# Will this change to a Trainium2 kernel pass its check?

The kernel runs 3 model parts in a row (internvit, dcn, santa) on the 8 cores of one Trainium2 chip. It is written with Tile and Bass and kept as a source tree under src/, which a build step joins into one file. The check builds it, runs it in the instruction-level simulator with the race detector on, and compares the outputs with a reference. The source before the change passes.

## The change

~~~diff
--- a/src/common/rows.py
+++ b/src/common/rows.py
@@ -75,11 +75,11 @@
             for c in range(chunks):
                 turn(env, ps[64 * d : 64 * d + 64, c, :], src[:, c, :])
         return ps[:].rearrange("p c d -> p (c d)")
-    def store(self, env, out, cuts):
+    def store(self, env, out, cuts, slots=slice(None)):
         for first, n, row in cuts:
             to = out[row : row + CORES * n, :].rearrange("(q d i) f -> d i q f", d=2, i=n)
             for i in blocks(n):
                 for d in (0, 1):
                     at = 64 * d + first
-                    env.nc.sync.dma_start(out=to[d][i], in_=env.sb[self.name][at + i.start : at + i.stop, :, :])
+                    env.nc.sync.dma_start(out=to[d][i, slots], in_=env.sb[self.name][at + i.start : at + i.stop, slots, :])
 
--- a/src/dcn/flow.py
+++ b/src/dcn/flow.py
@@ -10,19 +10,22 @@
     env.exchange.scatter(sb["dcn_hid1r"][:], sb["dcn_hid1"][:])
     first.cross(env, ring)
     env.exchange.scatter(sb["dcn_x1r"][:], sb["dcn_x1"][:])
+    back.finish_second(env)
     y0 = results.FirstHalfOfY0(env)
-    for q in range(3):
+    for q in (0, 1):
         y0.turn()
         y0.copy(q)
     return y0
-def tokens(env):
+def tokens(env, y0):
     ring, norm = env.banks.ring("dcn"), Norm(env, env.banks.ring("dcn_small"))
     env.stream.enter("dcn_deep2", depth=8, behind="third left")
     rest.deep2(env, ring)
     env.stream.enter("dcn_cross1", depth=8, upto="sa_wdown_4")
+    results.rows_of_y0s_second_half(env)
+    y0.store((0, 1))
     rest.cross1(env, ring, norm)
     deep = rest.deep3(env, ring, {0: [norm.statistics, norm.gain]})
     norm.inverse(MINE)
     norm.scale(MINE)
-    return norm, deep, back.total_second(env)
+    return norm, deep
 
--- a/src/internvit/back.py
+++ b/src/internvit/back.py
@@ -29,9 +29,7 @@
     env.exchange.gather(env.sb["dcn_xT"][:], env.sb["iv_yT0"][:], "R p c t -> S p R c t")
     mlp.down(env, 1, banks)
     send_part(env, 1)
-    warm.keep(env, banks[2], 2, env.sb["iv_hid1_0"][:])
-def total_second(env):
-    return finish.total(env, 1, env.banks.ring("y0_1"))
-def finish_second(env, ps):
-    finish.scale(env, 1, ps)
+    warm.keep(env, banks[2], 5, env.sb["iv_hid1_0"][:])
+def finish_second(env):
+    finish.scale(env, 1, finish.total(env, 1, env.banks.ring("y0_1")))
 
--- a/src/internvit/front.py
+++ b/src/internvit/front.py
@@ -88,7 +88,7 @@
     send_mix(env, 1)
     warm.keep(env, env.banks.ids("iv_warm")[0], 6, env.sb["iv_mixT"][:, 0])
     fold.bias(env, units)
-    warm.keep(env, env.banks.ids("iv_warm")[0], 9, env.sb["iv_mixT"][:, 0])
+    warm.keep(env, env.banks.ids("iv_warm")[0], 13, env.sb["iv_mixT"][:, 0])
     for step in folds:
         step()
 
--- a/src/internvit/plan.py
+++ b/src/internvit/plan.py
@@ -11,8 +11,8 @@
     "iv_mlp": (0, 1, 2, 3, 4, 5),
     "iv_small": (6, 7),
     "iv_second": (6, 7, 4),
-    "y0_0": (6, 7, 0, 1),
-    "y0_1": (0,),
+    "y0_0": (6, 4, 0, 1),
+    "y0_1": (7,),
 }
 def halves(name, shape, dtype, first, last):
     return [Buf(f"{name}{b}", shape, dtype, first[b], last[b]) for b in (0, 1)]
@@ -47,11 +47,11 @@
             Buf(f"iv_k{h}", [128, 1024], BF16, "load", "iv_proj0"),
             Buf(f"iv_max{h}", [128, 4, 65], BF16, "load", "iv_proj0"),
         ]
-    proj, up, down, finish = (("iv_proj0", "iv_proj1"), ("iv_up0", "iv_up1"), ("iv_down0", "iv_down1"), ("iv_finish0", "iv_finish1"))
+    proj, up, down, finish = (("iv_proj0", "iv_proj1"), ("iv_up0", "iv_up1"), ("iv_down0", "iv_down1"), ("iv_finish0", "dcn_first"))
     normed = ("iv_proj0", "iv_down0")
     out += halves("iv_mixr", [128, 8, 64], BF16, ("iv_values", "iv_values"), ("iv_proj0", "iv_up0"))
     out += halves("iv_xb", [128, 8, 64], F32, ("iv_attend0", "iv_attend0"), normed)
-    out += halves("iv_xbb", [128, 8, 64], F32, ("iv_attend0", "iv_attend0"), ("iv_finish0", "sa_norm"))
+    out += halves("iv_xbb", [128, 8, 64], F32, ("iv_attend0", "iv_attend0"), ("iv_finish0", "dcn_first"))
     out += halves("iv_x1", [128, 8, 64], BF16, proj, normed)
     out += halves("iv_c", [128, 8, 64], BF16, proj, normed)
     out += halves("iv_sq", [128, 8, 64], BF16, proj, normed)
@@ -62,6 +62,6 @@
         out += [Buf(f"iv_hid{b}_{m}", [128, 512], BF16, up[b], down[b]) for b in (0, 1)]
     out += halves("iv_part", [128, 8, 8, 64], BF16, down, ("iv_up1", "dcn_deep2"))
     out += halves("iv_recv", [128, 8, 512], BF16, ("iv_proj1", "iv_up1"), finish)
-    out += [Buf("iv_yT0", [128, 8, 64], BF16, "iv_finish0", "dcn_deep2"), Buf("iv_yT1", [128, 8, 64], BF16, "sa_norm", "sa_norm")]
+    out += [Buf("iv_yT0", [128, 8, 64], BF16, "iv_finish0", "dcn_deep2"), Buf("iv_yT1", [128, 8, 64], BF16, "dcn_first", "dcn_cross1")]
     return out
 
--- a/src/results.py
+++ b/src/results.py
@@ -6,7 +6,7 @@
 Y0 = (PairedRows("y0_0", 1024), PairedRows("y0_1", 1024))
 Y1, Y2 = SplitRows("y1", 1024), (Rows("y2", 0, 512), Rows("y2", 64, 512))
 def buffers():
-    out = [Y0[0].landing("dcn_first", "sa_finish"), Y0[1].landing("sa_norm", "sa_finish"), Y0[1].own("sa_norm", "sa_up")]
+    out = [Y0[0].landing("dcn_first", "sa_finish"), Y0[1].landing("dcn_deep2", "sa_finish"), Y0[1].own("dcn_deep2", "sa_norm")]
     for rows in (Y1, Y2[0]):
         out += [rows.landing("sa_norm", "sa_finish"), rows.own("sa_norm", "sa_finish")]
     return out
@@ -21,11 +21,12 @@
         self.turned.append(Y0[0].turn(self.env, self.ring, [xT[:, 2 * q + d] for d in (0, 1)]))
     def copy(self, q):
         self.env.nc.scalar.copy(self.env.sb["y0_0"][:, q, :], self.turned[q])
-    def store(self, after):
+    def store(self, slots):
         for _, rank in arms(self.env.tc, (ENG.SP,)):
             if rank == 0:
-                self.env.nc.sync.keepalive_nop([self.env.nc.sync.lower_ap(self.env.sb[n][:]) for n in after])
-                Y0[0].store(self.env, self.env.outs[0], CUTS[0])
+                if 0 in slots:
+                    Y0[1].store(self.env, self.env.outs[0], CUTS[1])
+                Y0[0].store(self.env, self.env.outs[0], CUTS[0], slice(slots[0], slots[-1] + 1))
 def clear_y2(env):
     for yT in ("sa_yT0", "sa_yT1"):
         env.nc.gpsimd.memset(env.sb[yT][:, :, PAIR:], 0.0)
@@ -36,14 +37,14 @@
 def send_y1(env, y1):
     env.nc.vector.tensor_copy(Y1.slots(env)[0], y1)
     send(env, Y1)
-def turn_second_half_of_y0(env):
+def rows_of_y0s_second_half(env):
     copy_twice(env, Y0[1], Y0[1].turn(env, env.banks.ring("y0_1"), [env.sb["iv_yT1"]]), env.nc.scalar.copy)
+    send(env, Y0[1])
 def send(env, rows):
     env.exchange.send_to_zero(rows.slots(env), rows.whole(env), rows.mine(env))
-def store_rows(env):
+def store_y1(env):
     for _, rank in arms(env.tc, (ENG.SP,)):
         if rank == 0:
-            Y0[1].store(env, env.outs[0], CUTS[1])
             Y1.store(env, env.outs[1], CUTS[0])
 def send_y2(env, half):
     rows = Y2[half]
--- a/src/santa/flow.py
+++ b/src/santa/flow.py
@@ -4,7 +4,7 @@
 from src.internvit import back
 from src.santa import finish, mlp, norm
 from src.santa.config import MINE, OTHERS
-def tokens(env, y0, dcn, deep, total):
+def tokens(env, y0, dcn, deep):
     norm.prepare(env)
     halves = [(slice(4 * g, 4 * g + 4), ps) for g, ps in enumerate(deep)]
     for chunks, ps in halves:
@@ -13,26 +13,28 @@
     env.exchange.gather(env.sb["sa_hall"][:], env.sb["sa_x"][:], "R p c t -> S p R c t")
     env.stream.enter("sa_norm", depth=8, after=["sa_hall"])
     statistics = norm.Statistics(env, env.banks.ring("sa_small"))
+    y0.turn()
     statistics.mean()
-    back.finish_second(env, total)
     y0.turn()
     statistics.variance()
     statistics.send()
-    y0.copy(3)
-    results.turn_second_half_of_y0(env)
+    spread = norm.Spread(env)
     for others in OTHERS:
         dcn.inverse(others)
+    for i, others in enumerate(OTHERS):
         dcn.scale(others)
         for chunks, ps in halves:
             dcn.join(others, chunks, ps)
+        if i == 0:
+            spread.combine()
+    y0.copy(2)
+    y0.copy(3)
+    y0.store((2, 3))
     results.clear_y2(env)
-    y0.store(["sa_hall"])
-def perceptron(env):
+    return spread
+def perceptron(env, spread):
     sb, banks = env.sb, env.banks.ids("sa_up")
-    results.send(env, results.Y0[1])
     warm.keep(env, env.banks.ids("sa_warm")[0], 10, sb["sa_wup_0"][:, 0, 0:512])
-    spread = norm.Spread(env)
-    spread.combine()
     env.tables.use(GELU)
     first = mlp.FirstUnits(env, banks[:3])
     spread.spread(env.banks.ring("sa_spread"))
@@ -40,7 +42,7 @@
     first.finish()
     results.send_y1(env, y1)
     mlp.up(env, banks[3:] + banks[:3], range(3, 8))
-    results.store_rows(env)
+    results.store_y1(env)
     for half in (0, 1):
         mlp.down(env, half, env.banks.ids("sa_down"))
         env.exchange.scatter(sb[f"sa_recv{half}"][:], sb[f"sa_part{half}"][:].rearrange("p s n t -> p s (n t)"))
--- a/src/schedule.py
+++ b/src/schedule.py
@@ -20,7 +20,7 @@
 from src.santa import plan as sa_plan
 from src.santa import weights as sa_weights
 STAGES = ["load", "iv_norm", "iv_values", "iv_attend0", "iv_proj0", "iv_proj1", "iv_up0", "iv_down0"]
-STAGES += ["iv_up1", "iv_finish0", "iv_down1", "dcn_first", "dcn_deep2", "dcn_cross1", "dcn_deep3", "iv_finish1", "dcn_join"]
+STAGES += ["iv_up1", "iv_finish0", "iv_down1", "dcn_first", "dcn_deep2", "dcn_cross1", "dcn_deep3", "dcn_join"]
 STAGES += ["sa_norm", "sa_up", "sa_down", "sa_finish"]
 def run(tc, ins, outs):
     with ExitStack() as stack:
@@ -61,8 +61,8 @@
         back.second_half(env)
         y0 = dcn_flow.columns(env)
     env.order.mark("third left", env.exchange.left)
-    with meet([sb[n][:] for n in ("dcn_hid2s", "dcn_statsr", "sa_hall", "sa_statsr")], 4, "fourth"):
-        sa_flow.tokens(env, y0, *dcn_flow.tokens(env))
-    with meet([sb[n][:] for n in (results.Y0[1].name, results.Y1.name, "sa_recv0", "sa_recv1", results.Y2[0].name)], 6, "fifth"):
-        sa_flow.perceptron(env)
+    with meet([sb[n][:] for n in ("dcn_hid2s", results.Y0[1].name, "dcn_statsr", "sa_hall", "sa_statsr")], 5, "fourth"):
+        spread = sa_flow.tokens(env, y0, *dcn_flow.tokens(env, y0))
+    with meet([sb[n][:] for n in (results.Y1.name, "sa_recv0", "sa_recv1", results.Y2[0].name)], 5, "fifth"):
+        sa_flow.perceptron(env, spread)
 
~~~

## Review

The diff moves the second-half finish into the dcn_first stage, moves y0_1's exchange into the fourth meeting, and changes the banks of the y0_0 and y0_1 rings. This look asks how src/schedule.py orders the stages, places the buffers, and opens each meeting with its count.

~~~text
$ cat -n src/schedule.py | sed -n '1,67p'
1	from contextlib import ExitStack
2	from src import results
3	from src.common import consts, vectors
4	from src.common.arena import Arena
5	from src.common.banks import Banks
6	from src.common.env import Env
7	from src.common.kinds import ENG, PSUM
8	from src.common.tables import LN_EXP
9	from src.dcn import config as dcn_config
10	from src.dcn import first as dcn_first
11	from src.dcn import flow as dcn_flow
12	from src.dcn import plan as dcn_plan
13	from src.dcn import weights as dcn_weights
14	from src.internvit import back, front, qkv
15	from src.internvit import config as iv_config
16	from src.internvit import plan as iv_plan
17	from src.internvit import weights as iv_weights
18	from src.santa import config as sa_config
19	from src.santa import flow as sa_flow
20	from src.santa import plan as sa_plan
21	from src.santa import weights as sa_weights
22	STAGES = ["load", "iv_norm", "iv_values", "iv_attend0", "iv_proj0", "iv_proj1", "iv_up0", "iv_down0"]
23	STAGES += ["iv_up1", "iv_finish0", "iv_down1", "dcn_first", "dcn_deep2", "dcn_cross1", "dcn_deep3", "iv_finish1", "dcn_join"]
24	STAGES += ["sa_norm", "sa_up", "sa_down", "sa_finish"]
25	def run(tc, ins, outs):
26	    with ExitStack() as stack:
27	        pool = stack.enter_context(tc.tile_pool(name="arena", bufs=1))
28	        psum = stack.enter_context(tc.tile_pool(name="banks", bufs=1, space=PSUM))
29	        weights = iv_weights.weights(ins) + dcn_weights.weights(ins) + sa_weights.weights(ins)
30	        bufs = consts.buffers(STAGES[0], STAGES[-1]) + vectors.buffers(STAGES[0], STAGES[-1])
31	        bufs += iv_plan.buffers() + dcn_plan.buffers() + sa_plan.buffers() + results.buffers()
32	        bufs += [b for w in weights for b in w.buffers()]
33	        env = Env(tc, ins, outs, Arena(pool, STAGES, bufs), Banks(psum, iv_plan.BANKS, dcn_plan.BANKS, sa_plan.BANKS))
34	        env.stream.add(iv_weights.first_loads(ins), weights)
35	        stack.enter_context(tc.manual_schedule(engines={ENG.PE, ENG.Activation, ENG.DVE, ENG.Pool, ENG.SP}))
36	        setup(env)
37	        layers(env)
38	def setup(env):
39	    env.tables.use(LN_EXP)
40	    env.rank.on(env.nc.scalar)
41	    env.stream.enter("load", depth=8, upto="dcn_wc1_15")
42	    iv_weights.early_vectors(env)
43	    qkv.prepare(env)
44	    for page, prefix, names in (
45	        (0, "internvit", iv_config.VECTORS),
46	        (0, "dcn", dcn_config.VECTORS),
47	        (1, "dcn", dcn_config.MORE_VECTORS),
48	        (1, "santa", sa_config.VECTORS),
49	    ):
50	        for v in names:
51	            env.vectors.load(page, f"{prefix}_{v}", env.ins[f"{prefix}_{v}"][:], env.nc.gpsimd)
52	def layers(env):
53	    sb, meet = env.sb, env.exchange.open
54	    units, steps = front.keys_and_values(env)
55	    with meet([sb[n][:] for n in ("iv_mixr0", "iv_mixr1", "iv_h2all0")], 3, "first"):
56	        folds = [lambda: dcn_first.fold(env, "dcn_wd1"), lambda: dcn_first.fold(env, "dcn_wc0"), lambda: dcn_first.bias_plus_one(env)]
57	        front.attention(env, units, steps, folds)
58	    with meet([sb[n][:] for n in ("iv_h2all1", "iv_recv0")], 2, "second"):
59	        back.first_half(env)
60	    with meet([sb[n][:] for n in ("dcn_xT", "iv_recv1", "dcn_hid1r", "dcn_x1r")], 4, "third"):
61	        back.second_half(env)
62	        y0 = dcn_flow.columns(env)
63	    env.order.mark("third left", env.exchange.left)
64	    with meet([sb[n][:] for n in ("dcn_hid2s", "dcn_statsr", "sa_hall", "sa_statsr")], 4, "fourth"):
65	        sa_flow.tokens(env, y0, *dcn_flow.tokens(env))
66	    with meet([sb[n][:] for n in (results.Y0[1].name, results.Y1.name, "sa_recv0", "sa_recv1", results.Y2[0].name)], 6, "fifth"):
67	        sa_flow.perceptron(env)
~~~

The schedule lines import Arena from src/common/arena.py and hand it the stages and buffers. This look asks how a Buf's first and last stage decide its bytes and whether the code refuses overlap or exhaustion.

~~~text
$ cat -n src/common/arena.py | sed -n '1,63p'
1	import random
2	from src.common.kinds import size_of
3	ALIGN = 64
4	SMALL = 2048
5	PROLOGUE = 3
6	LIMIT = 207 * 1024
7	class Buf:
8	    def __init__(self, name, shape, dtype, first, last, need=None, early=None):
9	        self.name, self.shape, self.dtype, self.first, self.last = name, list(shape), dtype, first, last
10	        self.need, self.early = need, early
11	    def bytes(self):
12	        n = size_of(self.dtype)
13	        for d in self.shape[1:]:
14	            n *= d
15	        return -(-n // ALIGN) * ALIGN
16	class Plan:
17	    def __init__(self, bufs, stages, seed):
18	        self.at = {s: i for i, s in enumerate(stages)}
19	        self.stages = stages
20	        self.placed, self.offset, self.born = [], {}, {}
21	        fixed, rng = [b for b in bufs if b.first is not None], random.Random(seed)
22	        rng.shuffle(fixed)
23	        weight = {b.name: b.bytes() * rng.uniform(1, 8) for b in fixed}
24	        fixed.sort(key=lambda b: (self.at[b.last] < PROLOGUE, -weight[b.name]))
25	        fits = all(self.put(b, self.at[b.first]) for b in fixed)
26	        born, self.lateness = 0, 0 if fits else float("inf")
27	        for b in bufs if fits else ():
28	            if b.first is None:
29	                tries = range(max(born, self.at[b.early]), self.at[b.need] + 1)
30	                born = next((s for s in tries if self.put(b, s)), len(stages))
31	                self.lateness += born * b.bytes() if born < len(stages) else float("inf")
32	    def put(self, b, born):
33	        last, n = self.at[b.last], b.bytes()
34	        assert born <= last, b.name
35	        busy = sorted((o, o + m) for o, m, lo, hi in self.placed if lo <= last and born <= hi)
36	        gaps, end = [], 0
37	        for o, e in busy + [(LIMIT, LIMIT)]:
38	            if o - end >= n:
39	                gaps.append((end, o))
40	            end = max(end, e)
41	        if not gaps:
42	            return False
43	        small = n < SMALL and b.first is not None
44	        spot = gaps[-1][1] - n if small else gaps[0][0] if b.first is None else min(gaps, key=lambda g: g[1] - g[0])[0]
45	        self.placed.append((spot, n, born, last))
46	        self.offset[b.name], self.born[b.name] = spot, self.stages[born]
47	        return True
48	def best_plan(bufs, stages, tries=200):
49	    plan = min((Plan(bufs, stages, seed) for seed in range(tries)), key=lambda p: p.lateness)
50	    assert plan.lateness < float("inf"), "arena: no plan fits"
51	    return plan
52	class Arena:
53	    def __init__(self, pool, stages, bufs):
54	        self.pool = pool
55	        self.bufs = {b.name: b for b in bufs}
56	        assert len(self.bufs) == len(bufs), "two buffers of one name"
57	        self.plan = best_plan(bufs, stages)
58	        self.tiles = {}
59	    def __getitem__(self, name):
60	        if name not in self.tiles:
61	            b = self.bufs[name]
62	            self.tiles[name] = self.pool.tile(b.shape, b.dtype, name=name, tag=name, offset=self.plan.offset[name])
63	        return self.tiles[name]
~~~

arena.py places any two buffers with disjoint stage ranges at possibly equal bytes. The plan's BANKS lists are handed to Banks in schedule.py line 33. This look asks how src/common/banks.py names PSUM tiles and hands out ring slots.

~~~text
$ cat -n src/common/banks.py | sed -n '1,26p'
1	from src.common.kinds import F32, size_of
2	BANK_BYTES, COUNT = 2048, 8
3	class Banks:
4	    def __init__(self, pool, *plans):
5	        self.pool, self.taken = pool, 0
6	        self.plan = {use: ids for plan in plans for use, ids in plan.items()}
7	        assert len(self.plan) == sum(map(len, plans)), "two uses of one name"
8	        assert all(0 <= i < COUNT for ids in self.plan.values() for i in ids)
9	    def take(self, bank, shape, dtype=F32):
10	        n = size_of(dtype)
11	        for d in shape[1:]:
12	            n *= d
13	        assert n <= BANK_BYTES
14	        self.taken += 1
15	        return self.pool.tile(list(shape), dtype, name=f"bank{bank}_{self.taken}", tag=f"bank{bank}", offset=bank * BANK_BYTES)
16	    def ids(self, use):
17	        return self.plan[use]
18	    def ring(self, use):
19	        return Ring(self, self.plan[use])
20	class Ring:
21	    def __init__(self, banks, ids):
22	        self.banks, self.ids, self.turn = banks, ids, 0
23	    def next(self, shape, dtype=F32):
24	        bank = self.ids[self.turn % len(self.ids)]
25	        self.turn += 1
26	        return self.banks.take(bank, shape, dtype)
~~~

The banks.py lines showed that each take makes a tile tagged by bank. Hazards: the banks of y0_0 and y0_1, y0_1's landing bytes, early spread.combine. This look asks which banks and stages src/dcn/plan.py holds.

~~~text
$ cat -n src/dcn/plan.py | sed -n '1,32p'
1	from src.common.arena import Buf
2	from src.common.kinds import BF16, F32
3	BANKS = {"dcn": (0, 1, 2, 3, 4, 5), "dcn_small": (6, 7), "y1": (3,)}
4	def buffers():
5	    return [
6	        Buf("dcn_bc0p1", [128, 2], F32, "load", "dcn_first"),
7	        Buf("dcn_xT", [128, 8, 8, 64], BF16, "iv_up1", "sa_norm"),
8	        Buf("dcn_own", [128, 2, 8, 64], BF16, "dcn_first", "dcn_first"),
9	        Buf("dcn_hid1", [128, 8, 256], BF16, "dcn_first", "dcn_deep2"),
10	        Buf("dcn_hid1r", [128, 8, 256], BF16, "iv_up1", "dcn_deep2"),
11	        Buf("dcn_x1", [128, 8, 256], BF16, "dcn_first", "dcn_deep2"),
12	        Buf("dcn_x1r", [128, 8, 256], BF16, "iv_up1", "dcn_cross1"),
13	        Buf("dcn_pair", [128, 8, 2, 64], BF16, "dcn_first", "dcn_cross1"),
14	        Buf("dcn_x1own", [128, 8, 128], BF16, "dcn_cross1", "dcn_cross1"),
15	        Buf("dcn_z", [128, 4, 128], F32, "dcn_cross1", "dcn_cross1"),
16	        Buf("dcn_x2", [128, 4, 128], BF16, "dcn_cross1", "dcn_cross1"),
17	        Buf("dcn_pivot", [128, 128], F32, "dcn_cross1", "sa_norm"),
18	        Buf("dcn_x1p", [128, 4, 128], F32, "dcn_cross1", "dcn_cross1"),
19	        Buf("dcn_c", [128, 8, 128], BF16, "dcn_cross1", "sa_norm"),
20	        Buf("dcn_sq", [128, 8, 128], BF16, "dcn_cross1", "dcn_deep3"),
21	        Buf("dcn_ss", [128, 128], F32, "dcn_deep3", "dcn_deep3"),
22	        Buf("dcn_stats", [128, 2, 128], F32, "dcn_deep3", "sa_norm"),
23	        Buf("dcn_statsr", [128, 2, 128], F32, "dcn_deep2", "sa_norm"),
24	        Buf("dcn_hid2", [128, 512], BF16, "dcn_deep2", "sa_norm"),
25	        Buf("dcn_hid2s", [128, 2, 512], BF16, "dcn_deep2", "dcn_deep3"),
26	        Buf("dcn_scratch", [128, 2, 128], F32, "dcn_deep3", "sa_norm"),
27	        Buf("dcn_total", [128, 128], F32, "dcn_deep3", "sa_norm"),
28	        Buf("dcn_inv", [128, 128], F32, "dcn_deep3", "sa_norm"),
29	        Buf("dcn_t", [128, 8, 128], F32, "dcn_deep3", "sa_norm"),
30	        Buf("dcn_u", [128, 8, 128], F32, "dcn_deep3", "sa_norm"),
31	        Buf("dcn_y1", [128, 8, 128], BF16, "dcn_deep3", "sa_finish"),
32	    ]
~~~

The plan gave dcn banks 0 to 5, dcn_small banks 6 and 7, and held dcn_hid1 and dcn_x1 to dcn_deep2, so the landing moved to dcn_deep2 cannot lie on them. This look asks which banks rest.py takes.

~~~text
$ cat -n src/dcn/rest.py | sed -n '1,44p'
1	from src.common.kinds import ACT, ds
2	from src.common.matmul import accumulate
3	from src.common.tokens import OWN
4	PAIR = 2 * OWN
5	def chunk(env, out, weight, x, biases, m):
6	    cols = slice(m * 128, (m + 1) * 128)
7	    pairs = [(env.stream.chunk(weight, c)[:, cols], part) for c, part in enumerate(x)]
8	    accumulate(env.nc, out, pairs + [env.vectors.bias_pair(b, m, PAIR) for b in biases])
9	def arrived(env, name):
10	    return [env.sb[name][:, r, 128 * j : 128 * j + 128] for r in range(8) for j in (0, 1)]
11	def deep2(env, ring):
12	    ps, hid2 = ring.next([128, 4, PAIR]), env.sb["dcn_hid2"][:]
13	    for m in range(4):
14	        chunk(env, ps[:, m, :], "dcn_wd2", arrived(env, "dcn_hid1r"), ["dcn_b_d2"], m)
15	    env.nc.scalar.activation(hid2, ps[:].rearrange("p m t -> p (m t)"), ACT.Relu)
16	    own = ds(env.rank.on(env.nc.vector) % 2, 1)
17	    env.nc.vector.tensor_copy(env.sb["dcn_hid2s"][:, own, :].rearrange("p o n -> p (o n)"), hid2)
18	    env.exchange.swap(env.sb["dcn_hid2s"][:], hid2, slots=True)
19	def cross1(env, ring, norm):
20	    nc, sb = env.nc, env.sb
21	    at = (env.rank.on(nc.vector) % 2) * 4
22	    nc.vector.tensor_copy(sb["dcn_x1own"][:].rearrange("p (r j) t -> p r (j t)", j=2), sb["dcn_x1r"][:, ds(at, 4), :])
23	    for chunks in (slice(0, 4), slice(4, 6), slice(6, 8)):
24	        ps = ring.next([128, chunks.stop - chunks.start, PAIR])
25	        for m in range(chunks.start, chunks.stop):
26	            chunk(env, ps[:, m - chunks.start, :], "dcn_wc1", arrived(env, "dcn_x1r"), ["dcn_b_c1"], m)
27	        if chunks.start == 0:
28	            norm.first(ps)
29	            continue
30	        if chunks.start == 4:
31	            norm.pivot()
32	        norm.rest(ps, chunks)
33	        if chunks.start == 4:
34	            norm.center_first()
35	def deep3(env, ring, between):
36	    x = [env.sb["dcn_hid2s"][:, c // 4, c % 4 * PAIR : (c % 4 + 1) * PAIR] for c in range(8)]
37	    deep = []
38	    for m in range(8):
39	        if m % 4 == 0:
40	            deep.append(ring.next([128, 4, PAIR]))
41	        chunk(env, deep[-1][:, m % 4, :], "dcn_wd3", x, ["dcn_b_d3", "dcn_b_n"], m)
42	        for work in between.get(m, []):
43	            work()
44	    return deep
~~~

rest.py with the tokens ring takes bank 0 for deep2, 1 to 3 for cross1, and 4 and 5 for deep3's halves. This look asks when src/dcn/norm.py takes banks 6 and 7 and what statistics, inverse and scale wait for.

~~~text
$ cat -n src/dcn/norm.py | sed -n '1,70p'
1	from src.common import halves
2	from src.common.kinds import ACT, ALU, repeat
3	from src.common.tokens import OWN
4	from src.dcn.config import CHUNKS, EPS
5	MINE = CHUNKS // 2
6	FIRST = MINE // 2
7	def sides(ap):
8	    dims = " ".join("abc"[: len(ap.shape) - 2])
9	    return ap.rearrange(f"p {dims} (s t) -> p {dims} s t", t=OWN)
10	class Norm:
11	    def __init__(self, env, ring):
12	        self.env, self.nc, self.sb = env, env.nc, env.sb
13	        self.means, self.squares = ring.next([128, 2, 2 * OWN]), ring.next([128, 2 * OWN])
14	        self.c, self.sq = self.sb["dcn_c"], self.sb["dcn_sq"]
15	    def product(self, ps, chunks):
16	        z = self.sb["dcn_z"][:, : chunks.stop - chunks.start]
17	        self.nc.vector.tensor_mul(z, ps[:], self.sb["dcn_pair"][:, chunks].rearrange("p m s t -> p m (s t)"))
18	        return z
19	    def first(self, ps):
20	        z = self.product(ps, slice(0, FIRST))
21	        self.nc.vector.tensor_add(self.sb["dcn_x2"][:], z, self.sb["dcn_x1own"][:, :FIRST])
22	    def pivot(self):
23	        nc, sb, pivot, out = self.nc, self.sb, self.sb["dcn_pivot"], self.means[:, 0, :]
24	        for m in range(FIRST):
25	            nc.tensor.matmul(out, self.env.consts.mean[FIRST * 128][:], sb["dcn_x2"][:, m, :], start=m == 0, stop=m == FIRST - 1)
26	        nc.scalar.copy(pivot[:], out)
27	        nc.vector.tensor_sub(sb["dcn_x1p"][:], sb["dcn_x1own"][:, FIRST:], repeat(pivot[:], 1, MINE - FIRST))
28	    def rest(self, ps, chunks):
29	        z = self.product(ps, chunks)
30	        self.nc.vector.tensor_add(self.c[:, chunks], z, self.sb["dcn_x1p"][:, chunks.start - FIRST : chunks.stop - FIRST])
31	        self.square(chunks)
32	    def center_first(self):
33	        self.nc.vector.tensor_sub(self.c[:, :FIRST], self.sb["dcn_x2"][:], repeat(self.sb["dcn_pivot"][:], 1, FIRST))
34	        self.square(slice(0, FIRST))
35	    def square(self, chunks):
36	        self.nc.scalar.activation(self.sq[:, chunks], self.c[:, chunks], ACT.Square)
37	    def statistics(self):
38	        nc, sb, weights = self.nc, self.sb, self.env.consts.mean[MINE * 128][:]
39	        mean, stats, ss = self.means[:, 1, :], sb["dcn_stats"], sb["dcn_ss"]
40	        for m in range(FIRST, MINE):
41	            if m == FIRST + 2:
42	                self._squares(range(0, m), weights)
43	            nc.tensor.matmul(mean, weights, self.c[:, m, :], start=m == FIRST, stop=m == MINE - 1)
44	        self._squares(range(FIRST + 2, MINE), weights)
45	        nc.vector.tensor_add(stats[:, 0, :], mean, sb["dcn_pivot"][:])
46	        nc.scalar.activation(ss[:], mean, ACT.Square)
47	        nc.vector.tensor_sub(stats[:, 1, :], self.squares[:], ss[:])
48	        self.env.exchange.swap(sb["dcn_statsr"][:], stats[:])
49	    def _squares(self, chunks, weights):
50	        for m in chunks:
51	            self.nc.tensor.matmul(self.squares[:], weights, self.sq[:, m, :], start=m == 0, stop=m == MINE - 1)
52	    def gain(self):
53	        g = self.env.vectors.spread("dcn_g_n", 2 * OWN)
54	        self.nc.vector.tensor_mul(self.c[:], self.c[:], g)
55	    def inverse(self, tokens):
56	        view = lambda name: sides(self.sb[name][:])
57	        mine, other, scratch = (view(n)[:, :, :, tokens] for n in ("dcn_stats", "dcn_statsr", "dcn_scratch"))
58	        total, pivot = view("dcn_total")[:, :, tokens], view("dcn_pivot")[:, :, tokens]
59	        halves.combine(self.env, view("dcn_inv")[:, :, tokens], total, scratch, mine, other, EPS)
60	        self.nc.vector.scalar_tensor_tensor(total, total, 0.5, pivot, ALU.mult, ALU.subtract)
61	    def scale(self, tokens):
62	        mean, inv = (sides(self.sb[f"dcn_{n}"][:])[:, :, tokens] for n in ("total", "inv"))
63	        c, t, u = (sides(self.sb[f"dcn_{n}"][:])[:, :, :, tokens] for n in "ctu")
64	        g = repeat(repeat(self.env.vectors.cols("dcn_g_n"), 2, 2), 3, len(range(OWN)[tokens]))
65	        self.nc.vector.tensor_mul(u, repeat(mean, 1, MINE), g)
66	        self.nc.vector.tensor_sub(t, c, u)
67	        self.nc.vector.tensor_mul(u, t, repeat(inv, 1, MINE))
68	    def join(self, tokens, chunks, deep):
69	        u, y1 = (sides(self.sb[name][:])[:, chunks, :, tokens] for name in ("dcn_u", "dcn_y1"))
70	        self.nc.vector.tensor_add(y1, u, sides(deep[:])[:, :, :, tokens])
~~~

norm.py line 13 showed Norm's constructor taking bank 6 for means and bank 7 for squares before deep2, with squares used later in statistics, while the changed rows_of_y0s_second_half takes bank 7 between. Which lines of docs state what happens where a newer tile takes the bytes of one still to be used?

~~~text
$ grep -rnE '(bufs=1|same tag|same slot|slot|overlap|live range|releas|offset=).*(tile|wait|use|slot)' docs
(library or docs, not printed)
~~~

The search pointed to docs/trainium-docs/programming-models/02-tile.md, where line 48 speaks of overlapping tiles placed by offset. This look asks whether earlier means earlier by allocation or by first write, and what happens to an older tile used later.

~~~text
$ cat -n docs/trainium-docs/programming-models/02-tile.md | sed -n '26,68p'
(library or docs, not printed)
~~~

02-tile.md line 48 counts a tile as earlier by its first write, so bank 7 passes from the changed rows to squares, written later, and not the reverse. This look asks which banks and stages santa's plan gives, since turns 2 and 3 now stay open in banks 0 and 1.

~~~text
$ cat -n src/santa/plan.py | sed -n '1,26p'
1	from src.common.arena import Buf
2	from src.common.kinds import BF16, F32
3	BANKS = {"sa_warm": (7,), "sa_up": (6, 1, 2, 4, 5, 0, 3), "sa_spread": (7,), "sa_down": (0, 1, 2, 3, 4, 5), "sa_small": (6, 7), "sa_total": (6, 7), "y2": (4, 5)}
4	def buffers():
5	    out = [Buf(f"sa_hid_{m}", [128, 192], BF16, "sa_up", "sa_down") for m in range(8)]
6	    out += [Buf(f"sa_pre_{m}", [128, 4, 48], F32, "sa_up", "sa_up") for m in range(8)]
7	    for half in (0, 1):
8	        out += [
9	            Buf(f"sa_part{half}", [128, 8, 4, 48], BF16, "sa_down", "sa_finish"),
10	            Buf(f"sa_recv{half}", [128, 8, 192], BF16, "sa_norm", "sa_finish"),
11	            Buf(f"sa_yT{half}", [128, 4, 64], BF16, "sa_norm", "sa_finish"),
12	        ]
13	    return out + [
14	        Buf("sa_x", [128, 8, 50], BF16, "dcn_deep3", "sa_finish"),
15	        Buf("sa_hall", [128, 8, 8, 50], BF16, "dcn_deep2", "sa_up"),
16	        Buf("sa_c", [128, 8, 48], BF16, "sa_norm", "sa_norm"),
17	        Buf("sa_sq", [128, 8, 48], BF16, "sa_norm", "sa_norm"),
18	        Buf("sa_stats", [1, 2, 48], F32, "sa_norm", "sa_finish"),
19	        Buf("sa_statsr", [1, 8, 2, 48], F32, "dcn_deep2", "sa_up"),
20	        Buf("sa_scratch", [1, 2, 4, 48], F32, "sa_up", "sa_up"),
21	        Buf("sa_rows", [1, 2, 4, 48], F32, "sa_up", "sa_up"),
22	        Buf("sa_rows_parts", [1, 2, 2, 4, 48], BF16, "sa_up", "sa_up"),
23	        Buf("sa_total", [128, 4, 48], F32, "sa_up", "sa_up"),
24	        Buf("sa_inv", [128, 4, 48], F32, "sa_up", "sa_up"),
25	        Buf("sa_coef", [128, 8, 2], F32, "sa_up", "sa_up"),
26	    ]
~~~

Beside the santa plan, the order of the norm's own steps decides the same hazard. This look asks what Statistics, Spread and combine in src/santa/norm.py write, read and take from PSUM.

~~~text
$ cat -n src/santa/norm.py | sed -n '1,50p'
1	from src.common import halves
2	from src.common.kinds import repeat
3	from src.dcn.norm import sides
4	from src.santa.config import EPS, HALF, MINE, OWN, PAIR
5	def tokens(env, chunks=slice(None)):
6	    return sides(env.sb["dcn_y1"][:])[:, chunks, :, MINE]
7	def prepare(env):
8	    for i, name in enumerate(("g_m", "b_m")):
9	        env.nc.vector.tensor_copy(env.sb["sa_x"][:, :, PAIR + i], env.vectors.cols(f"santa_{name}"))
10	def gain(env, chunks):
11	    g = repeat(repeat(env.vectors.cols("santa_g_m")[:, chunks], 2, 2), 3, OWN)
12	    out = env.sb["sa_x"][:, chunks, 0:PAIR].rearrange("p m (s t) -> p m s t", s=2)
13	    env.nc.vector.tensor_mul(out, tokens(env, chunks), g)
14	class Statistics:
15	    def __init__(self, env, ring):
16	        self.env, self.nc, self.sb = env, env.nc, env.sb
17	        self.means, self.squares = (ring.next([128, 2, OWN]) for _ in range(2))
18	        self.weights = env.consts.mean[HALF * 128][:]
19	    def mean(self):
20	        x, c, sq = tokens(self.env), self.sb["sa_c"][:], self.sb["sa_sq"][:]
21	        for m in range(HALF):
22	            self.nc.tensor.matmul(self.means[:], self.weights, x[:, m], start=m == 0, stop=m == HALF - 1)
23	        self.nc.vector.tensor_sub(c.rearrange("p m (s t) -> p m s t", s=2), x, repeat(self.means[:], 1, HALF))
24	        self.nc.vector.tensor_mul(sq, c, c)
25	    def variance(self):
26	        stats = self.sb["sa_stats"]
27	        for m in range(HALF):
28	            out = self.squares[:].rearrange("p s t -> p (s t)")
29	            self.nc.tensor.matmul(out, self.weights, self.sb["sa_sq"][:, m, :], start=m == 0, stop=m == HALF - 1)
30	        for i, ps in enumerate((self.means, self.squares)):
31	            self.nc.scalar.copy(stats[:, i, :], ps[0:1].rearrange("p s t -> p (s t)"))
32	    def send(self):
33	        self.env.exchange.gather(self.sb["sa_statsr"][:], self.sb["sa_stats"][:], "R p k t -> S p R k t")
34	class Spread:
35	    def __init__(self, env):
36	        self.env, self.nc, self.sb = env, env.nc, env.sb
37	        self.rows, self.parts = self.sb["sa_rows"], self.sb["sa_rows_parts"]
38	    def combine(self):
39	        mine, other = (self.sb["sa_statsr"][:, h::2].rearrange("p q k t -> p k q t") for h in (0, 1))
40	        halves.combine(self.env, self.rows[:, 0], self.rows[:, 1], self.sb["sa_scratch"][:], mine, other, EPS)
41	        high, low = self.parts[:, 0], self.parts[:, 1]
42	        self.nc.vector.tensor_copy(high, self.rows[:])
43	        self.nc.vector.tensor_sub(low, self.rows[:], high)
44	    def spread(self, ring):
45	        ps = ring.next([128, 2, 4, PAIR])
46	        for i in (0, 1):
47	            rhs = self.parts[:, i].rearrange("p k q t -> p (k q t)")
48	            self.nc.tensor.matmul(ps[:].rearrange("p k q t -> p (k q t)"), self.env.consts.ones[:], rhs, start=i == 0, stop=i == 1)
49	        self.nc.vector.tensor_copy(self.sb["sa_inv"][:], ps[:, 0])
50	        self.nc.vector.tensor_copy(self.sb["sa_total"][:], ps[:, 1])
~~~

sa_small has banks 6 and 7 alone, so turns 2 and 3 in banks 0 and 1 meet no Statistics tile. New hazard: combine writes sa_scratch, sa_rows and sa_rows_parts, planned from sa_up, before the loop's second pass. How many slices has OTHERS, and who uses these tiles and dcn_inv and dcn_total?

~~~text
$ grep -rnE '^(OTHERS|MINE|OWN|HALF|PAIR|CUTS)\b|import .*(OTHERS|OWN)|"sa_(scratch|rows|rows_parts)"|dcn_(inv|total)"|def combine|iv_finish1|dcn_x1own' src
src/internvit/proj.py:4:from src.common.tokens import OWN
src/internvit/config.py:2:HALF = 512
src/internvit/plan.py:50:    proj, up, down, finish = (("iv_proj0", "iv_proj1"), ("iv_up0", "iv_up1"), ("iv_down0", "iv_down1"), ("iv_finish0", "iv_finish1"))
src/internvit/finish.py:2:from src.common.tokens import OWN
src/schedule.py:23:STAGES += ["iv_up1", "iv_finish0", "iv_down1", "dcn_first", "dcn_deep2", "dcn_cross1", "dcn_deep3", "iv_finish1", "dcn_join"]
src/dcn/norm.py:3:from src.common.tokens import OWN
src/dcn/norm.py:5:MINE = CHUNKS // 2
src/dcn/norm.py:21:        self.nc.vector.tensor_add(self.sb["dcn_x2"][:], z, self.sb["dcn_x1own"][:, :FIRST])
src/dcn/norm.py:27:        nc.vector.tensor_sub(sb["dcn_x1p"][:], sb["dcn_x1own"][:, FIRST:], repeat(pivot[:], 1, MINE - FIRST))
src/dcn/norm.py:58:        total, pivot = view("dcn_total")[:, :, tokens], view("dcn_pivot")[:, :, tokens]
src/dcn/norm.py:59:        halves.combine(self.env, view("dcn_inv")[:, :, tokens], total, scratch, mine, other, EPS)
src/dcn/plan.py:14:        Buf("dcn_x1own", [128, 8, 128], BF16, "dcn_cross1", "dcn_cross1"),
src/dcn/plan.py:27:        Buf("dcn_total", [128, 128], F32, "dcn_deep3", "sa_norm"),
src/dcn/plan.py:28:        Buf("dcn_inv", [128, 128], F32, "dcn_deep3", "sa_norm"),
src/dcn/rest.py:3:from src.common.tokens import OWN
src/dcn/rest.py:4:PAIR = 2 * OWN
src/dcn/rest.py:22:    nc.vector.tensor_copy(sb["dcn_x1own"][:].rearrange("p (r j) t -> p r (j t)", j=2), sb["dcn_x1r"][:, ds(at, 4), :])
src/common/tokens.py:1:OWN = 64
src/common/tokens.py:2:CUTS = {0: ((0, 48, 0), (48, 16, 384)), 1: ((0, 64, 512),)}
src/common/halves.py:3:def combine(env, inv, total, scratch, mine, other, eps):
src/santa/norm.py:4:from src.santa.config import EPS, HALF, MINE, OWN, PAIR
src/santa/norm.py:37:        self.rows, self.parts = self.sb["sa_rows"], self.sb["sa_rows_parts"]
src/santa/norm.py:38:    def combine(self):
src/santa/norm.py:40:        halves.combine(self.env, self.rows[:, 0], self.rows[:, 1], self.sb["sa_scratch"][:], mine, other, EPS)
src/santa/config.py:2:OWN = 24
src/santa/config.py:3:PAIR = 2 * OWN
src/santa/config.py:5:MINE = slice(1, 48, 2)
src/santa/config.py:6:OTHERS = (slice(0, 48, 2), slice(48, 64))
src/santa/config.py:8:HALF = CHUNKS // 2
src/santa/flow.py:6:from src.santa.config import MINE, OTHERS
src/santa/plan.py:20:        Buf("sa_scratch", [1, 2, 4, 48], F32, "sa_up", "sa_up"),
src/santa/plan.py:21:        Buf("sa_rows", [1, 2, 4, 48], F32, "sa_up", "sa_up"),
src/santa/plan.py:22:        Buf("sa_rows_parts", [1, 2, 2, 4, 48], BF16, "sa_up", "sa_up"),
~~~

The search over src showed combine defined in src/common/halves.py at line 3. Which of the tiles handed to it does it write, and on which engine?

~~~text
$ grep -rnE . src/common/halves.py
1:from src.common.kinds import ALU
2:from src.common.norms import rstd
3:def combine(env, inv, total, scratch, mine, other, eps):
4:    nc, a, b = env.nc, scratch[:, 0], scratch[:, 1]
5:    nc.vector.tensor_sub(a, mine[:, 0], other[:, 0])
6:    nc.vector.scalar_tensor_tensor(a, a, 0.25, a, ALU.mult, ALU.mult)
7:    nc.vector.tensor_add(b, mine[:, 1], other[:, 1])
8:    nc.vector.scalar_tensor_tensor(b, b, 0.5, a, ALU.mult, ALU.add)
9:    rstd(env, inv, b, eps, a)
10:    nc.vector.tensor_add(total, mine[:, 0], other[:, 0])
~~~

The offsets of sa_rows, sa_scratch and sa_rows_parts stayed unread, so that hazard is open. Does the build place one of them on dcn_inv or dcn_total and find a cycle of waits?

## Verdict

1. The change moves y0's second half into the third and fourth meetings, changes its banks, and runs spread.combine between the two passes over OTHERS.
2. Bank 7: Norm takes squares there before the y0_1 turn, but squares is written later, in statistics; 02-tile.md line 48 orders by first write. Closed.
3. Banks 0 and 1: turns 2 and 3 stay open to the end, while sa_small holds 6 and 7 and deep3 holds 4 and 5. Closed.
4. y0_1 landing: dcn_hid1, dcn_x1, iv_part1 and iv_yT0 last through dcn_deep2, so it cannot share their bytes. Closed.
5. Weightiest: sa_scratch, sa_rows and sa_rows_parts (1536 bytes each) are planned for sa_up alone. Before, combine ran after both passes. Now its DVE writes precede the second dcn.scale, which reads dcn_total and dcn_inv (512 bytes each), planned to sa_norm.
6. The stages are disjoint, and arena.py line 44 packs such small buffers from the top, so an overlap is likely. The write then waits for a later DVE read: a cycle. The offsets were not read, so this stays open and is weighed as firing.

Forecast: deadlock.

## The check

~~~text
tile_stack_internvit_dcn_santa.py: 51 modules, 1701 lines
E   concourse.bass_interp.DeadlockException: Deadlock detected!
E   Tile sa_scratch_5478 (needed by I-5479, InstTensorTensor from src/common/halves.py:5) is waiting for a slot of tag 'sa_scratch' (without tag= or offset=, a tile's tag is its name) of pool 'arena' (bufs=1); live tiles on the bytes of that tag's free slots: dcn_total_5354.
E   Tile bank1_145_5912 (needed by I-5930, InstMatmult from src/common/matmul.py:3) is waiting for a slot of tag 'bank1' of pool 'banks' (bufs=1); all of that tag's slots are held by bank1_142_5425.
E   If the tiles on a line above must be live at the same time, raise bufs= for their tag or give some of them another tag.
E   If tiles on the same bytes must be live at the same time, give one of them other bytes, for example with offset= or a larger ring window.
Core 0 deadlocked waiting for tile slot sa_scratch_5478 (space=SB, bytes=196608, tag=Some("sa_scratch_arena_95")) in I-5479
Core 0 deadlocked waiting for tile slot bank1_145_5912 (space=PSUM, bytes=262144, tag=Some("bank1_banks_98")) in I-5930
(cores stuck: [0]; every core's waits and its program are in check.log)
1 failed
~~~

## Finding the cause

The build found the cycle: sa_scratch waits for bytes held by dcn_total. bank1_145 waits for bank1_142, likely turn 3 of y0, whose copy follows combine in the order of emission. This run asks whether holding combine's three tiles from sa_norm frees both.

The message names sa_scratch, needed by halves.py line 5, waiting while dcn_total is live on its bytes. src/santa/plan.py lines 20 to 22 plan sa_scratch, sa_rows and sa_rows_parts from sa_up, and dcn/plan.py line 27 ends dcn_total at sa_norm, so the arena may give them the same bytes. The change in src/santa/flow.py moved spread.combine to the end of the first pass over OTHERS. DVE must write sa_scratch there, but dcn_total is released after dcn.scale of the second pass, which stands behind that write on DVE. The bank1 line likely follows from this: y0.copy(3) stands after combine on Activation, whose rstd runs an activation, so turn 3 keeps its bank.

~~~diff
--- a/src/santa/plan.py
+++ b/src/santa/plan.py
@@ -17,9 +17,9 @@
         Buf("sa_sq", [128, 8, 48], BF16, "sa_norm", "sa_norm"),
         Buf("sa_stats", [1, 2, 48], F32, "sa_norm", "sa_finish"),
         Buf("sa_statsr", [1, 8, 2, 48], F32, "dcn_deep2", "sa_up"),
-        Buf("sa_scratch", [1, 2, 4, 48], F32, "sa_up", "sa_up"),
-        Buf("sa_rows", [1, 2, 4, 48], F32, "sa_up", "sa_up"),
-        Buf("sa_rows_parts", [1, 2, 2, 4, 48], BF16, "sa_up", "sa_up"),
+        Buf("sa_scratch", [1, 2, 4, 48], F32, "sa_norm", "sa_up"),
+        Buf("sa_rows", [1, 2, 4, 48], F32, "sa_norm", "sa_up"),
+        Buf("sa_rows_parts", [1, 2, 2, 4, 48], BF16, "sa_norm", "sa_up"),
         Buf("sa_total", [128, 4, 48], F32, "sa_up", "sa_up"),
         Buf("sa_inv", [128, 4, 48], F32, "sa_up", "sa_up"),
         Buf("sa_coef", [128, 8, 2], F32, "sa_up", "sa_up"),
~~~

The arena likely still finds a plan, with the three tiles on bytes apart from dcn_total and dcn_inv. The build should then order both waits named in the message, and the check likely passes with outputs that match the reference.

~~~text
tile_stack_internvit_dcn_santa.py: 51 modules, 1701 lines
Relative error of output 0 in the simulator: 3.244e-03
Relative error of output 1 in the simulator: 5.148e-03
Relative error of output 2 in the simulator: 5.715e-03
1 passed
~~~

## Why

The change to src/santa/flow.py put spread.combine between the two passes that scale and join OTHERS, while src/santa/plan.py still planned sa_scratch, sa_rows and sa_rows_parts from sa_up. dcn_total was planned only to sa_norm, so the arena could place sa_scratch on its bytes. The build stopped with sa_scratch, needed by src/common/halves.py line 5 on DVE, waiting on the live dcn_total, which the second dcn.scale, emitted later on DVE, still had to read. Planning the three tiles from sa_norm passed. That patch moved all three together, so the runs do not isolate sa_rows or sa_rows_parts; the bank1 wait went with it, its link likely but not isolated. In these runs, combine after both passes held with its tiles planned from sa_up, combine between them failed with that plan, and held once they were planned from sa_norm.

Read before the verdict: src/schedule.py:1-67, src/common/arena.py:1-63, src/common/banks.py:1-26, src/dcn/plan.py:1-32, src/dcn/rest.py:1-44, src/dcn/norm.py:1-70, docs/trainium-docs/programming-models/02-tile.md:26-68, src/santa/plan.py:1-26, src/santa/norm.py:1-50.
